# Will this change to a Trainium2 kernel pass its check?

The kernel runs 3 model parts in a row (falcon3, mt5d, qwen306) on the 8 cores of one Trainium2 chip. It is written with Tile and Bass and kept as a source tree under src/, which a build step joins into one file. The check builds it, runs it in the instruction-level simulator with the race detector on, and compares the outputs with a reference. The source before the change passes.

## The change

~~~diff
--- a/src/common/arena.py
+++ b/src/common/arena.py
@@ -15,7 +15,8 @@
     placed = []
     def apart(a, b):
         first, then = (a, b) if a.last < b.first else (b, a)
-        return first.last < then.first and (not slack or first.until + slack * first.margin <= then.since)
+        margin = first.margin if first.margin > 5 else first.margin * slack
+        return first.last < then.first and first.until + margin <= then.since
     for b in sorted(bufs, key=lambda b: (-b.bytes, b.first)):
         at = 0
         for o in sorted((o for o in placed if not apart(o, b)), key=lambda o: o.offset):
@@ -30,10 +31,10 @@
     for b in used:
         b.first, b.last = spans[b.name]
         b.since, b.until = clock[b.first], clock[b.last]
-        b.margin = 15.0 if b.name in lent else 3.0
+        b.margin = 12.0 if b.name in lent else 3.0
         if b.name in loaded:
             b.margin = 0.0
-    for slack in (1.0, 0.8, 0.6, 0.4, 0.2, 0.0):
+    for slack in (1.5, 1.0, 0.6, 0.3, 0.0):
         if solve(used, slack) <= SBUF_BYTES:
             return {b.name: b for b in used}
     raise AssertionError(f"SBUF plan needs {solve(used)} of {SBUF_BYTES} bytes")
--- a/src/falcon3/attention.py
+++ b/src/falcon3/attention.py
@@ -22,6 +22,6 @@
         mm_group(nc, mix[:, e, :], [(v[:, k, e, :], sb[f"f_pt{h}"][:, k, :]) for k in range(h + 1)])
     nc.scalar.copy(sb[f"f_mix{h}"][:], mix[:].rearrange("p e t -> p (e t)"))
     exchange.gather(env, f"mix{h}", sb[f"f_mix{h}"][:])
-    env.weaver.signal(f"mix{h}", 5.0)
+    env.weaver.signal(f"mix{h}", 5.5)
     yield 0.4, 0
 
--- a/src/falcon3/config.py
+++ b/src/falcon3/config.py
@@ -9,8 +9,7 @@
 FIRST = 16
 SEND = (2 * H + H + 2 * FIRST, 2 * H + H)
 class Block:
-    def __init__(self, name, t0, n, banks):
-        self.name, self.t0, self.n, self.banks = name, t0, n, banks
-        self.half, self.at = t0 // H, t0 % H
-BLOCKS = (Block("a", 0, 128, (3, 4)), Block("b", 128, 64, (0, 1)), Block("c", 192, 64, (0, 1)))
+    def __init__(self, name, half, banks):
+        self.name, self.half, self.banks, self.t0, self.n = name, half, banks, half * H, H
+BLOCKS = (Block("a", 0, (3, 4)), Block("b", 1, (0, 1)))
 
--- a/src/falcon3/ffn.py
+++ b/src/falcon3/ffn.py
@@ -20,7 +20,7 @@
         yield 0, 0.4
 def hidden(env, b, i, grain):
     nc, sb = env.nc, env.sb
-    x = sb[f"f_h{b.half}"][:, :, b.at : b.at + b.n]
+    x = sb[f"f_h{b.half}"]
     ps = env.ps.tile([128, 4, b.n], F32, b.banks[i % 2], "gu")
     for j in range(4):
         w, m = ("f_wg", "f_wu")[j // 2] + str(i // 2), (2 * i + j % 2) % 4
@@ -45,9 +45,8 @@
             (nc.vector.tensor_copy if i % 2 else nc.scalar.copy)(y[:, 4 * i : 4 * i + 4, :], ps[:])
         yield cost(c.HT, b.n), 0
 def block(env, b, grain=16, after_tiles=None, after_hidden=None):
-    if b.at == 0:
-        yield f"x1{b.half}"
-        yield from normed(env, b.half)
+    yield f"x1{b.half}"
+    yield from normed(env, b.half)
     for i in range(c.HT // 2):
         yield f"loaded:f_wu{i // 2}1"
         if i >= 2:
--- a/src/falcon3/output.py
+++ b/src/falcon3/output.py
@@ -10,7 +10,7 @@
     exchange.open(env, f"y0g_{b.name}", f"f_y0all_{b.name}")
     own = sb[f"f_y0_{b.name}"]
     y = sum8(env, sb[f"f_yall_{b.name}"], 128, 2 * b.n, 2, "y0")
-    x1 = sb[f"f_res{b.half}"][:, :, b.at : b.at + b.n]
+    x1 = sb[f"f_res{b.half}"][:]
     nc.vector.tensor_tensor(own[:].rearrange("p (m t) -> p m t", m=2), y[:].rearrange("p (m t) -> p m t", m=2), x1, ALU.add)
     exchange.gather(env, f"y0g_{b.name}", own[:])
     env.weaver.signal(f"y0g_{b.name}", 5.5)
--- a/src/falcon3/tasks.py
+++ b/src/falcon3/tasks.py
@@ -44,7 +44,9 @@
     qkv.rope(env, acc, 1)
     yield 0, 2.0
     yield from attention.attend(env, 1)
+    env.weaver.signal("attended")
 def project(env, h):
+    yield "attended"
     yield f"mix{h}"
     yield from oproj.project(env, h)
     if h == 0:
--- a/src/mt5d/attention.py
+++ b/src/mt5d/attention.py
@@ -106,7 +106,7 @@
     sb, s_ = env.sb, b.name
     exchange.open(env, f"m0_{s_}", f"m_mixall0_{s_}")
     if b.split:
-        x0 = sb[b.x0][:, 0:3, :].rearrange("p r (m t) -> p (r m) t", m=2)
+        x0 = sb[b.x0][:, 0:3, :].rearrange("p r (m t) -> p (r m) t", m=2)[:, :, 0 : b.n]
     else:
         x0 = sb[b.x0][:]
     yield from normed(env, b, x0, "mt5d_g_a", bank)
--- a/src/qwen306/cache.py
+++ b/src/qwen306/cache.py
@@ -24,7 +24,6 @@
 def keys(env, bank):
     nc, sb = env.nc, env.sb
     for half in range(2):
-        env.stream.open(f"keys{half}")
         yield f"loaded:q_kn{half}"
         for b in range(0, 8, 2):
             ps = env.ps.tile([128, 2, c.ST, 128], BF16, bank, "kT")
--- a/src/qwen306/plan.py
+++ b/src/qwen306/plan.py
@@ -48,7 +48,7 @@
 def loads(env):
     add, ins = env.stream.add, env.ins
     for b in range(2):
-        add(f"q_kn{b}", cache(ins["qwen306_k_past"])[:, b * 8 : b * 8 + 8], f"keys{b}")
+        add(f"q_kn{b}", cache(ins["qwen306_k_past"])[:, b * 8 : b * 8 + 8], "keys")
     for buf, name in (("q_wq", "w_q"), ("q_wk", "w_k"), ("q_wv", "w_v")):
         add(buf, tiles(ins, name), "qwen")
     for b in range(2):
--- a/src/schedule.py
+++ b/src/schedule.py
@@ -19,20 +19,20 @@
     cache.prepare(env)
 def gate_qwen(env):
     env.stream.open("qwen")
-def ffns(env):
-    yield from ffn.block(env, f.BLOCKS[1], grain=8)
-    yield from ffn.block(env, f.BLOCKS[2], grain=8, after_hidden=gate_qwen)
 def first_block(env):
     exchange.open(env, "s0", "m_firstall")
-    yield from ffn.block(env, f.BLOCKS[0], after_tiles=m_tasks.send_first)
-def outputs(env, b):
-    yield from output.reduce(env, b)
-    yield from output.store(env, b)
+    yield from ffn.block(env, f.BLOCKS[0], after_tiles=m_tasks.send_first, after_hidden=gate_keys)
+def gate_keys(env):
+    env.stream.open("keys")
+def keys(env):
+    yield "loaded:q_kn0"
+    cache.rope_matrix(env)
+    yield from cache.keys(env, 2)
 def play(env):
     f_plan.loads(env)
     m_plan.loads(env)
     q_plan.loads(env)
-    a, b, c = f.BLOCKS
+    a, b = f.BLOCKS
     env.weaver.run([
         ("front", f_tasks.front(env, early)),
         ("project0", f_tasks.project(env, 0)),
@@ -41,18 +41,15 @@
         ("short", m_tasks.short(env, 6)),
         ("qwen306", q_tasks.chain(env, 6)),
         ("memory", memory.task(env, 2)),
-        ("ffns", ffns(env)),
-        ("keys", q_keys(env)),
-        ("y0_a", outputs(env, a)),
-        ("y0_b", outputs(env, b)),
+        ("reduce_a", output.reduce(env, a)),
+        ("reduce_b", output.reduce(env, b)),
+        ("ffn_b", ffn.block(env, b, grain=8, after_hidden=gate_qwen)),
+        ("keys", keys(env)),
         ("block_a", m_tasks.block(env, m.BLOCKS["a"], 3)),
         ("block_b", m_tasks.block(env, m.BLOCKS["b"], 3)),
-        ("y0_c", outputs(env, c)),
+        ("store_a", output.store(env, a)),
+        ("store_b", output.store(env, b)),
     ])
-def q_keys(env):
-    yield "loaded:m_wd"
-    cache.rope_matrix(env)
-    yield from cache.keys(env, 2)
 def run(tc, ins, outs):
     with tc.manual_schedule():
         environment.perform(tc, ins, outs, all_bufs(), DECLARED, play)
~~~

## Review

The change merges falcon3 blocks b and c, changes arena margins, and reorders weaver tasks. How does src/common/arena.py decide which buffers may share bytes, and what do since, until and margin mean?

~~~text
$ cat -n src/common/arena.py | sed -n '1,53p'
1	from concourse import mybir
2	SBUF_BYTES = 207 * 1024
3	BANK = 2048
4	F32, BF16 = mybir.dt.float32, mybir.dt.bfloat16
5	WIDTH = {F32: 4, BF16: 2}
6	class Buf:
7	    def __init__(self, name, shape, dtype):
8	        self.name, self.shape, self.dtype = name, list(shape), dtype
9	        size = WIDTH[dtype]
10	        for n in shape[1:]:
11	            size *= n
12	        self.bytes = -(-size // 32) * 32
13	        self.offset = self.first = self.last = self.since = self.until = self.margin = None
14	def solve(bufs, slack=0.0):
15	    placed = []
16	    def apart(a, b):
17	        first, then = (a, b) if a.last < b.first else (b, a)
18	        return first.last < then.first and (not slack or first.until + slack * first.margin <= then.since)
19	    for b in sorted(bufs, key=lambda b: (-b.bytes, b.first)):
20	        at = 0
21	        for o in sorted((o for o in placed if not apart(o, b)), key=lambda o: o.offset):
22	            if at + b.bytes <= o.offset:
23	                break
24	            at = max(at, o.offset + o.bytes)
25	        b.offset = at
26	        placed.append(b)
27	    return max(b.offset + b.bytes for b in placed)
28	def place(bufs, spans, clock, lent, loaded):
29	    used = [b for b in bufs if b.name in spans]
30	    for b in used:
31	        b.first, b.last = spans[b.name]
32	        b.since, b.until = clock[b.first], clock[b.last]
33	        b.margin = 15.0 if b.name in lent else 3.0
34	        if b.name in loaded:
35	            b.margin = 0.0
36	    for slack in (1.0, 0.8, 0.6, 0.4, 0.2, 0.0):
37	        if solve(used, slack) <= SBUF_BYTES:
38	            return {b.name: b for b in used}
39	    raise AssertionError(f"SBUF plan needs {solve(used)} of {SBUF_BYTES} bytes")
40	class Arena:
41	    def __init__(self, pool, plan):
42	        self.pool, self.plan, self.tiles = pool, plan, {}
43	    def __getitem__(self, name):
44	        if name not in self.tiles:
45	            b = self.plan[name]
46	            self.tiles[name] = self.pool.tile(b.shape, b.dtype, name=name, offset=b.offset)
47	        return self.tiles[name]
48	class Banks:
49	    def __init__(self, pool):
50	        self.pool, self.count = pool, 0
51	    def tile(self, shape, dtype, bank, name="ps"):
52	        self.count += 1
53	        return self.pool.tile(list(shape), dtype, name=f"{name}_{self.count}", offset=bank * BANK)
~~~

The arena lets two buffers share bytes when one span ends before the other begins and, at a nonzero slack, the clock gap also covers the scaled margin; the change keeps the 12.0 margin of lent buffers that are not loaded at every slack. In src/common/weave.py, how do the task order, signals and time costs decide which task advances next, and what happens when no task can advance?

~~~text
$ cat -n src/common/weave.py | sed -n '1,52p'
1	class Weaver:
2	    def __init__(self, env):
3	        self.env, self.now, self.step, self.events, self.log, self.taken = env, 0.0, 0, {}, [], set()
4	    def signal(self, name, delay=0.0):
5	        assert name not in self.events, name
6	        self.events[name] = None
7	        self._raised.append((name, delay))
8	    def unlock(self, name):
9	        self.taken.remove(name)
10	    def spawn(self, generator):
11	        self._spawned.append(generator)
12	    def ready_at(self, task):
13	        at = task["at"]
14	        if task["need"] is not None and task["need"].startswith("lock:"):
15	            at = float("inf") if task["need"][5:] in self.taken else at
16	        elif task["need"] is not None:
17	            when = self.events.get(task["need"])
18	            at = float("inf") if when is None else max(at, when)
19	        return at
20	    def run(self, tasks):
21	        live = [dict(name=name, gen=gen, at=0.0, need=None) for name, gen in tasks]
22	        while live:
23	            ready = [t for t in live if self.ready_at(t) <= self.now]
24	            if not ready:
25	                at = min(self.ready_at(t) for t in live)
26	                assert at < float("inf"), f"tasks wait for ever: {[(t['name'], t['need']) for t in live]}"
27	                self.now = at
28	                continue
29	            task = ready[0]
30	            if task["need"] is not None and task["need"].startswith("lock:"):
31	                self.taken.add(task["need"][5:])
32	            task["need"], self._raised, self._spawned = None, [], []
33	            self.step += 1
34	            self.env.begin(self.step)
35	            begun = self.now
36	            said = next(task["gen"], None)
37	            done = said is None
38	            said = said or (0.0, 0.0)
39	            if isinstance(said, str):
40	                task["need"] = said
41	            else:
42	                self.now += said[0]
43	                task["at"] = self.now + said[1]
44	            place = next((i for i, t in enumerate(live) if t is task), 0)
45	            for generator in self._spawned:
46	                live.insert(place, dict(name=task["name"] + "+", gen=generator, at=self.now, need=None))
47	            for name, delay in self._raised:
48	                self.events[name] = self.now + delay
49	            if done:
50	                live.remove(task)
51	            self.log.append((round(begun, 2), task["name"], said))
52	        return self.now
~~~

weave.py picks the first ready task and asserts if none can ever be ready. In src/common/stream.py, what does open do on a group name, and in what order are loads issued?

~~~text
$ cat -n src/common/stream.py | sed -n '1,27p'
1	RING = 8
2	RATE = 0.3e6
3	LATENCY = 2.5
4	class Stream:
5	    def __init__(self, env):
6	        self.env, self.waiting, self.count, self.free_at, self.loaded = env, [], 0, 0.0, set()
7	        self.ring = [env.tc.alloc_semaphore(f"stream{i}") for i in range(RING)]
8	    def add(self, name, source, gate="start"):
9	        self.waiting.append((name, source, gate))
10	    def open(self, gate):
11	        for name, source, g in self.waiting:
12	            if g == gate:
13	                self.issue(name, source)
14	        self.waiting = [w for w in self.waiting if w[2] != gate]
15	    def wait_for(self, name):
16	        sync = self.env.nc.sync
17	        sync.keepalive_nop([sync.lower_ap(self.env.sb[name][:])])
18	    def issue(self, name, source):
19	        env = self.env
20	        self.loaded.add(name)
21	        sem = self.ring[self.count % RING]
22	        self.count += 1
23	        tile = env.sb[name]
24	        with env.tc.tile_critical(done={(sem, 16): [tile]}):
25	            env.nc.sync.dma_start(out=tile[:], in_=source).then_inc(sem, 16)
26	        self.free_at = max(self.free_at, env.weaver.now) + env.sizes[name] * 128 / RATE
27	        env.weaver.events[f"loaded:{name}"] = self.free_at + LATENCY
~~~

open on a stream group issues its loads in the order they were added. Hazards to settle: shared bytes under new margins, banks 0, 1, 2 and 3 across tasks, and a gate opened too late. What yields and banks does src/falcon3/ffn.py have?

~~~text
$ cat -n src/falcon3/ffn.py | sed -n '1,67p'
1	from concourse import mybir
2	from src.common import exchange
3	from src.common.arena import F32
4	from src.common.gate import silu_gate
5	from src.common.norm import column_sums, inv_rms
6	from src.common.pe import cost, mm_group
7	from src.falcon3 import config as c
8	ALU = mybir.AluOpType
9	def normed(env, h):
10	    nc, sb = env.nc, env.sb
11	    x, r = sb[f"f_xall{h}"], sb[f"f_r{h}"]
12	    ps = env.ps.tile([128, c.H], F32, 2, "r")
13	    column_sums(env, ps[:], [x[:, core, 2 * c.H : 3 * c.H] for core in range(8)])
14	    inv_rms(env, r[:], ps[:], c.D)
15	    yield cost(8, c.H), 0.9
16	    for k in range(0, c.KT, 2):
17	        src = x[:, k // 2, 0 : 2 * c.H].rearrange("p (m t) -> p m t", m=2)
18	        row = r[:].unsqueeze(1).to_broadcast([128, 2, c.H])
19	        (nc.gpsimd if k % 6 == 4 else nc.vector).tensor_tensor(sb[f"f_h{h}"][:, k : k + 2, :], src, row, ALU.mult)
20	        yield 0, 0.4
21	def hidden(env, b, i, grain):
22	    nc, sb = env.nc, env.sb
23	    x = sb[f"f_h{b.half}"][:, :, b.at : b.at + b.n]
24	    ps = env.ps.tile([128, 4, b.n], F32, b.banks[i % 2], "gu")
25	    for j in range(4):
26	        w, m = ("f_wg", "f_wu")[j // 2] + str(i // 2), (2 * i + j % 2) % 4
27	        cols = slice(m * 128, (m + 1) * 128)
28	        for k in range(c.KT):
29	            nc.tensor.matmul(ps[:, j, :], lhsT=sb[f"{w}{k // 8}"][:, k % 8, cols], rhs=x[:, k, :], start=k == 0, stop=k == c.KT - 1)
30	            if (k + 1) % grain == 0:
31	                yield cost(grain, b.n), 0
32	    env.weaver.spawn(gate(env, b, i, ps))
33	def gate(env, b, i, ps):
34	    t = env.sb[f"f_t_{b.name}"][:, i % 2]
35	    yield from silu_gate(env, env.sb[f"f_hid_{b.name}"][:, 2 * i : 2 * i + 2, :], ps[:, 0:2, :], ps[:, 2:4, :], t, 2 * b.n)
36	    env.weaver.signal(f"hid_{b.name}{i}")
37	def down(env, b, i, grain):
38	    nc, sb = env.nc, env.sb
39	    hid = sb[f"f_hid_{b.name}"]
40	    y = sb[f"f_y_{b.name}"][:].rearrange("p r (m t) -> p (r m) t", m=2)
41	    ps = env.ps.tile([128, 4, b.n], F32, b.banks[i % 2], "down")
42	    for j in range(4):
43	        mm_group(nc, ps[:, j, :], [(sb[f"f_wd{i}"][:, k, j * 128 : j * 128 + 128], hid[:, k, :]) for k in range(c.HT)])
44	        if j == 3:
45	            (nc.vector.tensor_copy if i % 2 else nc.scalar.copy)(y[:, 4 * i : 4 * i + 4, :], ps[:])
46	        yield cost(c.HT, b.n), 0
47	def block(env, b, grain=16, after_tiles=None, after_hidden=None):
48	    if b.at == 0:
49	        yield f"x1{b.half}"
50	        yield from normed(env, b.half)
51	    for i in range(c.HT // 2):
52	        yield f"loaded:f_wu{i // 2}1"
53	        if i >= 2:
54	            yield f"hid_{b.name}{i - 2}"
55	        yield from hidden(env, b, i, grain)
56	    if after_hidden:
57	        after_hidden(env)
58	    exchange.open(env, f"y0s_{b.name}", f"f_yall_{b.name}")
59	    yield f"hid_{b.name}{c.HT // 2 - 1}"
60	    for i in range(4):
61	        yield f"loaded:f_wd{i}"
62	        yield from down(env, b, i, grain)
63	        if b.name == "a" and i == 1:
64	            yield 0, 0.3
65	            after_tiles(env)
66	    exchange.spread(env, f"y0s_{b.name}", env.sb[f"f_y_{b.name}"][:].rearrange("p r f -> p (r f)"))
67	    env.weaver.signal(f"y0s_{b.name}", 6.0)
~~~

In src/falcon3/output.py, what do reduce and store wait for, which banks do they use, and do they yield while a bank is held?

~~~text
$ cat -n src/falcon3/output.py | sed -n '1,29p'
1	from concourse import mybir
2	from src.common import exchange
3	from src.common.arena import BF16
4	from src.common.exchange import sum8
5	from src.common.pe import cost, transpose
6	ALU = mybir.AluOpType
7	def reduce(env, b):
8	    nc, sb = env.nc, env.sb
9	    yield f"y0s_{b.name}"
10	    exchange.open(env, f"y0g_{b.name}", f"f_y0all_{b.name}")
11	    own = sb[f"f_y0_{b.name}"]
12	    y = sum8(env, sb[f"f_yall_{b.name}"], 128, 2 * b.n, 2, "y0")
13	    x1 = sb[f"f_res{b.half}"][:, :, b.at : b.at + b.n]
14	    nc.vector.tensor_tensor(own[:].rearrange("p (m t) -> p m t", m=2), y[:].rearrange("p (m t) -> p m t", m=2), x1, ALU.add)
15	    exchange.gather(env, f"y0g_{b.name}", own[:])
16	    env.weaver.signal(f"y0g_{b.name}", 5.5)
17	    yield cost(8, 2 * b.n), 0
18	def store(env, b):
19	    nc, sb = env.nc, env.sb
20	    yield f"y0g_{b.name}"
21	    tiles = sb[f"f_y0all_{b.name}"][:].rearrange("p r (m t) -> p (r m) t", m=2)
22	    out = sb[f"f_out_{b.name}"]
23	    for i in range(2):
24	        ps = env.ps.tile([b.n, 8, 128], BF16, 2, "nat")
25	        for k in range(8):
26	            transpose(env, ps[:, k, :], tiles[:, i * 8 + k, :])
27	        (nc.scalar.copy if i else nc.vector.tensor_copy)(out[:, i * 1024 : (i + 1) * 1024], ps[:].rearrange("p k n -> p (k n)"))
28	        yield 8 * 0.06, 1.0
29	    nc.sync.dma_start(out=env.outs[0][b.t0 : b.t0 + b.n, :], in_=out[:])
~~~

In src/falcon3/tasks.py, where does the new attended signal sit, and can the task that raises it wait for something that project raises?

~~~text
$ cat -n src/falcon3/tasks.py | sed -n '1,53p'
1	from src.common import consts, exchange, gains
2	from src.falcon3 import attention, oproj, plan, prep, qkv
3	def front(env, extra):
4	    nc = env.nc
5	    env.stream.open("x")
6	    plan.load_small(env)
7	    nc.scalar.preload_act_table_set("natural_log_exp_and_others")
8	    consts.build(env)
9	    env.ranks()
10	    plan.load_own(env)
11	    gains.load(env)
12	    consts.causal(nc, env.sb["f_mask"][:], 128)
13	    extra(env)
14	    nc.vector.tensor_copy(env.sb["f_ga32"][:], env.sb["f_ga"][:])
15	    acc = qkv.accumulators(env)
16	    prep.transposed(env, 0)
17	    prep.transposed(env, 1)
18	    prep.squares(env, 0)
19	    prep.squares(env, 1)
20	    qkv.project(env, acc, 0)
21	    prep.transposed(env, 2)
22	    qkv.project(env, acc, 1)
23	    prep.transposed(env, 3)
24	    prep.squares(env, 2)
25	    prep.squares(env, 3)
26	    prep.stats(env)
27	    qkv.project(env, acc, 2)
28	    prep.tables(env)
29	    qkv.project(env, acc, 3)
30	    for h in range(2):
31	        exchange.open(env, f"mix{h}", f"f_mixall{h}")
32	        exchange.open(env, f"x1{h}", f"f_xall{h}")
33	    yield 14.0, 0
34	    qkv.rope(env, acc, 0)
35	    qkv.values(env, acc, 0)
36	    yield 2.2, 0
37	    at = attention.attend(env, 0)
38	    yield next(at)
39	    env.rank_pe()
40	    qkv.values(env, acc, 1)
41	    prep.own(env)
42	    gains.build(env, 7)
43	    yield from at
44	    qkv.rope(env, acc, 1)
45	    yield 0, 2.0
46	    yield from attention.attend(env, 1)
47	def project(env, h):
48	    yield f"mix{h}"
49	    yield from oproj.project(env, h)
50	    if h == 0:
51	        env.stream.wait_for("f_xall0")
52	        env.stream.open("ffn")
53	        env.stream.open("mt5d")
~~~

In src/qwen306/plan.py, which gates hold the loads, and does any other load there carry the gate name keys?

~~~text
$ cat -n src/qwen306/plan.py | sed -n '1,61p'
1	from src.common.arena import BF16, F32, Buf
2	from src.qwen306 import config as c
3	def bufs():
4	    w = [
5	        Buf("q_kn0", [128, 8, c.ST, 128], BF16),
6	        Buf("q_kn1", [128, 8, c.ST, 128], BF16),
7	        Buf("q_kT0", [128, 8, c.PAST], BF16),
8	        Buf("q_kT1", [128, 8, c.PAST], BF16),
9	        Buf("q_v0", [128, 8, c.ST, 128], BF16),
10	        Buf("q_v1", [128, 8, c.ST, 128], BF16),
11	        Buf("q_wq", [128, c.K, 256], BF16),
12	        Buf("q_wk", [128, c.K, 128], BF16),
13	        Buf("q_wv", [128, c.K, 128], BF16),
14	        Buf("q_wo", [128, c.G, c.D], BF16),
15	        Buf("q_wg", [128, c.K, c.OWN_FFN], BF16),
16	        Buf("q_wu", [128, c.K, c.OWN_FFN], BF16),
17	        Buf("q_wd", [128, c.KH, c.D], BF16),
18	    ]
19	    a = [
20	        Buf("q_rot", [128, 128], F32),
21	        Buf("q_rope", [128, 128], BF16),
22	        Buf("q_maskT", [c.B, 128], BF16),
23	        Buf("q_x", [128, c.K, c.B], BF16),
24	        Buf("q_h", [128, c.K, c.B], BF16),
25	        Buf("q_sq", [128, c.K, c.B], BF16),
26	        Buf("q_xg", [128, c.K, c.B], F32),
27	        Buf("q_r", [128, c.B], F32),
28	        Buf("q_r3", [128, 48], F32),
29	        Buf("q_sq3", [128, 48], F32),
30	        Buf("q_qk", [128, 48], BF16),
31	        Buf("q_vn", [c.B, 128], BF16),
32	        Buf("q_kx", [128, c.B], BF16),
33	        Buf("q_qb", [128, c.B, 32], BF16),
34	        Buf("q_qf", [128, 4, 32], BF16),
35	        Buf("q_stat", [128, 3], F32),
36	        Buf("q_p", [128, c.COLS], BF16),
37	        Buf("q_pt", [128, 5, 128], BF16),
38	        Buf("q_mix", [128, c.G, c.B], BF16),
39	        Buf("q_x1", [128, c.K, c.B], F32),
40	        Buf("q_th", [128, c.KH, c.B], F32),
41	        Buf("q_hid", [128, c.KH, c.B], BF16),
42	        Buf("q_y2", [128, c.K, c.B], BF16),
43	        Buf("q_out", [c.B, c.D], BF16),
44	    ]
45	    for i in range(2):
46	        a += [Buf(f"q_send{i}", [128, c.K, c.B], BF16), Buf(f"q_recv{i}", [128, 8, c.K * c.B], BF16)]
47	    return w + a
48	def loads(env):
49	    add, ins = env.stream.add, env.ins
50	    for b in range(2):
51	        add(f"q_kn{b}", cache(ins["qwen306_k_past"])[:, b * 8 : b * 8 + 8], f"keys{b}")
52	    for buf, name in (("q_wq", "w_q"), ("q_wk", "w_k"), ("q_wv", "w_v")):
53	        add(buf, tiles(ins, name), "qwen")
54	    for b in range(2):
55	        add(f"q_v{b}", cache(ins["qwen306_v_past"])[:, b * 8 : b * 8 + 8], "qwen")
56	    for buf, name in (("q_wo", "w_o"), ("q_wg", "w_gate"), ("q_wu", "w_up"), ("q_wd", "w_down")):
57	        add(buf, tiles(ins, name), "qwen")
58	def tiles(ins, name):
59	    return ins["qwen306_" + name].rearrange("(k p) n -> p k n", p=128)
60	def cache(past):
61	    return past.rearrange("b o (p s) e -> p (b o) s e", s=c.ST)
~~~

In lines 81 to 137 of src/mt5d/attention.py, how does the changed x0 meet its readers?

~~~text
$ cat -n src/mt5d/attention.py | sed -n '81,137p'
81	    yield 0, 0.3 + 0.002 * b.n
82	def project_mix(env, b, i, w, x, out, bank):
83	    nc, sb = env.nc, env.sb
84	    mix = sb[f"m_mixall{i}_{b.name}"][:].rearrange("p (g h) (m t) -> p g m h t", h=2, m=2)
85	    halves = 2 if b.split else 1
86	    for i, (lo, hi) in enumerate(b.groups):
87	        y = env.ps.tile([128, hi - lo, b.n], F32, bank + i, "o")
88	        for d in range(lo, hi):
89	            cols = slice(d * 128, (d + 1) * 128)
90	            target = y[:, d - lo, :].rearrange("p (h t) -> p h t", h=halves)
91	            mm_group(nc, target, [(sb[f"{w}{m}"][:, g, cols], mix[:, g, m, 0:halves]) for m in range(2) for g in range(c.G)])
92	        nc.vector.tensor_tensor(out[:, lo:hi, :], y[:], x[:, lo:hi, :], ALU.add)
93	        yield cost(8 * (hi - lo), b.n), 0
94	def self_mix(env, b, bank):
95	    nc, sb, s_ = env.nc, env.sb, b.name
96	    yield project_self(env, b, bank), 0.6
97	    s = scores(env, b, sb[b.keys_buf][:, :, 0 : b.keys], b.keys, bank)
98	    yield 0.4, 0.2
99	    neg, stat, p, mask = (sb[f"{name}_{s_}"] for name in ("m_neg", "m_stat", "m_ps", "m_mask"))
100	    window = env.ds((1 - env.half_dve) * b.w, b.keys) if b.split else slice(0, b.keys)
101	    for i, rows in enumerate(slot_rows(b)):
102	        out, part = p[rows, i, 0 : b.keys], s[rows, i, :]
103	        yield from masked_softmax(env, out, part, mask[rows, window], neg[rows, i, :], stat[rows, i, :], b.keys)
104	    yield from mixed(env, b, 0, p, [sb[v][:] for v in b.values], bank)
105	def self_attention(env, b, bank):
106	    sb, s_ = env.sb, b.name
107	    exchange.open(env, f"m0_{s_}", f"m_mixall0_{s_}")
108	    if b.split:
109	        x0 = sb[b.x0][:, 0:3, :].rearrange("p r (m t) -> p (r m) t", m=2)
110	    else:
111	        x0 = sb[b.x0][:]
112	    yield from normed(env, b, x0, "mt5d_g_a", bank)
113	    yield "loaded:m_wv"
114	    yield from banks_of(env, b, self_mix(env, b, bank))
115	    yield "loaded:m_wo1"
116	    yield from projected(env, b, 0, "m_wo", x0, sb[f"m_x1_{s_}"][:], bank)
117	def cross_mix(env, b, bank):
118	    nc, sb, s_ = env.nc, env.sb, b.name
119	    ps = env.ps.tile([128, 2, b.w], F32, bank, "q")
120	    query_groups(env, b, "m_wcq", ps)
121	    take_queries(env, b, ps[:])
122	    yield cost(12, b.w), 0.4
123	    s = scores(env, b, sb["m_kc"], c.S, bank)
124	    yield 0.7 + 0.7 * b.slots, 0.2
125	    stat, p = sb[f"m_stat_{s_}"], sb[f"m_pc_{s_}"]
126	    for i, rows in enumerate(slot_rows(b)):
127	        yield from softmax(env, p[rows, i, :], s[rows, i, :], stat[rows, 2 + i, :], c.S)
128	    yield from mixed(env, b, 1, p, [sb["m_vc"][:, k, :] for k in range(c.SK)], bank)
129	def cross_attention(env, b, bank):
130	    sb, s_ = env.sb, b.name
131	    exchange.open(env, f"m1_{s_}", f"m_mixall1_{s_}")
132	    yield from normed(env, b, sb[f"m_x1_{s_}"][:], "mt5d_g_c", bank)
133	    yield "loaded:m_wcq"
134	    yield "memory"
135	    yield from banks_of(env, b, cross_mix(env, b, bank))
136	    yield "loaded:m_wco1"
137	    yield from projected(env, b, 1, "m_wco", sb[f"m_x1_{s_}"], sb[f"m_x2_{s_}"][:], bank)
~~~

In src/mt5d/config.py, what are b.split, b.x0 and b.n?

~~~text
$ grep -rnE . src/mt5d/config.py
1:D, HEAD, FFN, S = 768, 64, 2048, 640
2:K = D // 128
3:G = 4
4:HW = 192
5:TILES = (0, 64)
6:HEADS = ((0, 0), (0, 64), (1, 64))
7:OWN_FFN = FFN // 8
8:SCALE = 0.125
9:SK = S // 128
10:class Block:
11:    def __init__(self, name, t0, n, w, x0, keys_buf):
12:        self.name, self.t0, self.n, self.w, self.x0, self.keys_buf = name, t0, n, w, x0, keys_buf
13:        self.keys = t0 + n
14:        self.split = w < n
15:        self.slots = 1 + (w == 64)
16:        self.rows = ((0, 0, 64), (0, 64, 64), (1, 64, 64)) if w == 64 else ((0, 0, 64), (0, 64, 32), (0, 96, 32))
17:        self.values = ["m_v_" + name] if t0 == 0 else ["m_v_a", "m_v_" + name]
18:        self.pad = 128 * len(self.values)
19:        self.part = n // 8
20:        self.groups = ((0, 4), (4, 6)) if self.split else ((0, 6),)
21:BLOCKS = {
22:    "s": Block("s", 0, 16, 16, "m_x0_s", "m_k_s"),
23:    "a": Block("a", 0, 128, 64, "f_y0all_a", "m_k"),
24:    "b": Block("b", 128, 64, 32, "f_y0all_b", "m_k"),
25:}
~~~

mt5d blocks a and b take their x0 from falcon3's f_y0all_a and f_y0all_b; with the change, block b's 64 tokens are a slice of 128; open hazards remain SBUF size with earlier q_kn loads, and banks 0 to 3. In src/qwen306/cache.py, in what bank and with what yields do keys and rope_matrix run, and which buffers do they read?

~~~text
$ grep -rnE . src/qwen306/cache.py
1:from concourse import mybir
2:from src.common import consts, gains
3:from src.common.arena import BF16
4:from src.common.pe import transpose
5:from src.qwen306 import config as c
6:ALU = mybir.AluOpType
7:def prepare(env):
8:    nc, sb = env.nc, env.sb
9:    rot = sb["q_rot"][:]
10:    consts.diagonal(nc, rot, 128, -1.0, ahead=-64)
11:    nc.gpsimd.affine_select(out=rot, in_=rot, pattern=[[-1, 128]], compare_op=ALU.not_equal, fill=1.0, base=64, channel_multiplier=1)
12:    nc.gpsimd.memset(sb["q_maskT"][:], 0.0)
13:    nc.gpsimd.affine_select(
14:        out=sb["q_maskT"][:], in_=sb["q_maskT"][:], pattern=[[-4, 4], [-1, 16], [0, 2]],
15:        compare_op=ALU.is_equal, fill=consts.OFF, base=0, channel_multiplier=1,
16:    )
17:    nc.gpsimd.memset(sb["q_qb"][:], 0.0)
18:    nc.gpsimd.memset(sb["q_qf"][:], 0.0)
19:def rope_matrix(env):
20:    nc, sb = env.nc, env.sb
21:    cos, sin = gains.of(env, "qwen306_cos"), gains.of(env, "qwen306_sin")
22:    nc.vector.tensor_scalar(sb["q_rot"][:], sb["q_rot"][:], sin, None, ALU.mult)
23:    nc.vector.scalar_tensor_tensor(sb["q_rope"][:], sb["ident32"][:], cos, sb["q_rot"][:], ALU.mult, ALU.add)
24:def keys(env, bank):
25:    nc, sb = env.nc, env.sb
26:    for half in range(2):
27:        env.stream.open(f"keys{half}")
28:        yield f"loaded:q_kn{half}"
29:        for b in range(0, 8, 2):
30:            ps = env.ps.tile([128, 2, c.ST, 128], BF16, bank, "kT")
31:            for i in range(2):
32:                for s in range(c.ST):
33:                    transpose(env, ps[:, i, s, :], sb[f"q_kn{half}"][:, b + i, s, :])
34:            for i, copy in enumerate((nc.vector.tensor_copy, nc.scalar.copy)):
35:                copy(sb[f"q_kT{half}"][:, b + i, :], ps[:, i].rearrange("p s e -> p (s e)"))
36:            yield 8 * 0.06, 0.9
37:    env.weaver.signal("keys")
~~~

In src/common/norm.py, does the norm flatten its input x, which for block b is now a strided slice of 64 out of 128 tokens?

~~~text
$ grep -rnE . src/common/norm.py
1:from concourse import mybir
2:from src.common.pe import cost
3:ALU = mybir.AluOpType
4:ACT = mybir.ActivationFunctionType
5:AX = mybir.AxisListType
6:F32 = mybir.dt.float32
7:def inv_rms(env, out, ssq, width):
8:    nc = env.nc
9:    nc.scalar.activation(out, ssq, ACT.Ln, bias=env.sb["eps"][:], scale=1.0 / width)
10:    nc.scalar.activation(out, out, ACT.Exp, scale=-0.5)
11:def column_sums(env, out, parts):
12:    for i, part in enumerate(parts):
13:        env.nc.tensor.matmul(out, lhsT=env.sb["ones"][:], rhs=part, start=i == 0, stop=i == len(parts) - 1)
14:def apply_norm(env, out, xg, r, K, T):
15:    env.nc.vector.tensor_tensor(out, xg, r.unsqueeze(1).to_broadcast([128, K, T]), ALU.mult)
16:def norm(env, out, x, gain, K, T, width, tmp, bank):
17:    nc = env.nc
18:    nc.scalar.activation(tmp["sq"], x, mybir.ActivationFunctionType.Square)
19:    nc.vector.tensor_tensor(tmp["xg"], x, gain.unsqueeze(2).to_broadcast([128, K, T]), ALU.mult)
20:    yield 0, 0.3 + K * T / 1200
21:    ps = env.ps.tile([128, T], F32, bank, "norm")
22:    column_sums(env, ps[:], [tmp["sq"][:, k, :] for k in range(K)])
23:    inv_rms(env, tmp["r"], ps[:], width)
24:    yield cost(K, T), 0.65 + T / 600
25:    apply_norm(env, out, tmp["xg"], tmp["r"], K, T)
26:    yield 0, 0.25 + K * T / 900
~~~

Those lines showed that norm.py never flattens x, that keys, reduce, store and normed each empty bank 2 before a yield, and that banks 0 and 1 go to ffn_b. SBUF size stays open. In src/falcon3/oproj.py, what does project leave live, what does it signal and with which bank, now that it waits for attended?

~~~text
$ cat -n src/falcon3/oproj.py | sed -n '1,26p'
1	from concourse import mybir
2	from src.common import exchange, gains
3	from src.common.arena import F32
4	from src.common.pe import cost, mm_group
5	from src.falcon3 import config as c
6	ALU = mybir.AluOpType
7	ACT = mybir.ActivationFunctionType
8	def project(env, h):
9	    nc, sb = env.nc, env.sb
10	    y = env.ps.tile([128, 2, c.H], F32, 4 + h, "o")
11	    mix = sb[f"f_mixall{h}"][:].rearrange("p r (e t) -> p r e t", e=2)
12	    for m in range(2):
13	        cols = slice(m * 128, (m + 1) * 128)
14	        mm_group(nc, y[:, m, :], [(sb["f_wo"][:, r, e, cols], mix[:, r, e, :]) for r in range(8) for e in range(2)])
15	    x1, sq, send = sb[f"f_res{h}"], sb[f"f_sq{h}"], sb[f"f_send{h}"]
16	    nc.vector.tensor_tensor(x1[:], y[:], sb["f_xown"][:, :, h * c.H : (h + 1) * c.H], ALU.add)
17	    gain = gains.of(env, "falcon3_g_m")
18	    nc.scalar.activation(sq[:], x1[:], ACT.Square)
19	    for m in range(2):
20	        nc.vector.tensor_scalar(send[:, m * c.H : (m + 1) * c.H], x1[:, m, :], gain[:, m : m + 1], None, ALU.mult)
21	    nc.vector.tensor_tensor(send[:, 2 * c.H : 3 * c.H], sq[:, 0, :], sq[:, 1, :], ALU.add)
22	    if h == 0:
23	        nc.gpsimd.tensor_copy(send[:, 3 * c.H :].rearrange("p (m t) -> p m t", m=2), x1[:, :, 0 : c.FIRST])
24	    exchange.gather(env, f"x1{h}", send[:])
25	    env.weaver.signal(f"x1{h}", 6.5)
26	    yield cost(32, c.H), 1.2
~~~

oproj.py uses bank 4 or 5 within one step. The guard on lent sources and the exact SBUF total stay open. Does the changed kernel build, run without a race, and match the reference?

## Verdict

1. The change merges falcon3 blocks b and c, opens both q_kn loads at the end of ffn_a's hidden phase, splits reduce from store, delays project until "attended", and alters arena margins.
2. Shared bytes: arena line 18 formerly let slack 0.0 drop every margin; the new rule keeps 12.0 for lent buffers that are not loaded. The guard on a broadcast source was not read, so it stays open, and likely holds.
3. SBUF size: q_kn0 and q_kn1 ([128, 8, c.ST, 128] in BF16 each) now start while f_wg and f_wu may be live. The placement was not computed; it likely fits. This weighs most.
4. Banks: normed, reduce, store and keys empty bank 2 before each yield. Banks 0 and 1 go to ffn_b, whose x11 comes from project, behind "attended".
5. Waits: front raises "attended" after attend(env, 1); project raises nothing that the lines of front await. Loads, then keys, follow the one open("keys"). Whether falcon3's attention.py awaits another event was not read; likely not.
6. Values: mt5d block b has n = 64 and takes 0:64 of f_y0all_b's 128 tokens; norm.py and project_mix take strided slices.
7. Ring: stream.py is unchanged; its count was not traced and stays open. The outcome is likely a pass.

Forecast: passes.

## The check

~~~text
tile_stack_falcon3_mt5d_qwen306.py: 37 modules, 1501 lines
Relative error of output 0 in the simulator: 4.362e-03
Relative error of output 1 in the simulator: 7.114e-03
Relative error of output 2 in the simulator: 7.183e-03
1 passed
~~~

## What the pass rests on

The check passed with relative errors of 4.362e-03, 7.114e-03 and 7.183e-03, without saying why. ffn.py lines 24 to 31 hold a PSUM tile in b.banks across yields, so the banks of block a and of the merged block b carry weight once ffn_a and ffn_b interleave. Which banks does the changed src/falcon3/config.py give to blocks a and b?

~~~text
$ cat -n src/falcon3/config.py | sed -n '1,15p'
1	T, D, HEAD, FFN = 256, 2048, 256, 8192
2	H = 128
3	OWN = D // 8
4	OWN_FFN = FFN // 8
5	KT = D // 128
6	HT = OWN_FFN // 128
7	CHUNK = 512
8	ROOT_SCALE = 0.25
9	FIRST = 16
10	SEND = (2 * H + H + 2 * FIRST, 2 * H + H)
11	class Block:
12	    def __init__(self, name, half, banks):
13	        self.name, self.half, self.banks, self.t0, self.n = name, half, banks, half * H, H
14	BLOCKS = (Block("a", 0, (3, 4)), Block("b", 1, (0, 1)))
~~~

In src/common/pe.py, what cost does the weaver charge for a group of matmuls?

~~~text
$ cat -n src/common/pe.py | sed -n '1,8p'
1	def mm_group(nc, out, pairs):
2	    pairs = list(pairs)
3	    for i, (lhsT, rhs) in enumerate(pairs):
4	        nc.tensor.matmul(out, lhsT=lhsT, rhs=rhs, start=i == 0, stop=i == len(pairs) - 1)
5	def transpose(env, out, in_, rows=128, ident="ident"):
6	    env.nc.tensor.transpose(out, in_, env.sb[ident][0:rows, 0:rows])
7	def cost(count, n, clock=1.95):
8	    return count * max(0.031, n / clock / 1000 + 0.004)
~~~

config.py line 14 gives block a banks 3 and 4 and block b banks 0 and 1; pe.py line 8 makes hidden of block b 64 matmuls of 0.0696, about 4.5 in all, split by grain 8. ffn_a stands before ffn_b in the list and can cut in there. Does the kernel still build when block b takes the banks of block a?

The separate banks of the blocks let ffn_a and ffn_b interleave. hidden at ffn.py lines 24 to 31 keeps its tile over yields, and ffn_a, earlier in the task list, can resume inside it when a load arrives. With banks 3 and 4 for both, a matmul of ffn_a would write a tile on a bank that ffn_b still fills. At that point hidden of ffn_b still has matmuls into the older tile to issue, and gate (lines 33 to 35) has yet to use it. The build should then stop with a deadlock.

~~~diff
--- a/src/falcon3/config.py
+++ b/src/falcon3/config.py
@@ -11,5 +11,5 @@
 class Block:
     def __init__(self, name, half, banks):
         self.name, self.half, self.banks, self.t0, self.n = name, half, banks, half * H, H
-BLOCKS = (Block("a", 0, (3, 4)), Block("b", 1, (0, 1)))
+BLOCKS = (Block("a", 0, (3, 4)), Block("b", 1, (3, 4)))
 
~~~

Deadlock at the build, likely: Tile's scheduler reports a tile slot or release wait, with a "gu" or "down" PSUM tile of bank 3 or 4 waiting behind instructions written later on the tensor engine; no simulator run starts.

~~~text
tile_stack_falcon3_mt5d_qwen306.py: 37 modules, 1501 lines
E   concourse.bass_interp.DeadlockException: Deadlock detected!
E   Tile q_kn0_1219 (needed by I-3652, InstRemoteWaitInc from src/common/stream.py:24) is waiting for a slot of tag 'offset=8192 bytes=8192 bufs=1 align_bytes=32' of pool 'arena' (bufs=1); live tiles on the bytes of that tag's free slots: f_h0_821.
E   Tile gu_27_1083 (needed by I-1084, InstMatmult from src/falcon3/ffn.py:29) is waiting for a slot of tag 'offset=6144 bytes=2048 bufs=1 align_bytes=32' of pool 'banks' (bufs=1); all of that tag's slots are held by gu_25_990.
E   If the tiles on a line above must be live at the same time, raise bufs= for their tag or give some of them another tag.
E   If tiles on the same bytes must be live at the same time, give one of them other bytes, for example with offset= or a larger ring window.
Core 0 deadlocked waiting for tile slot q_kn0_1219 (space=SB, bytes=1048576, tag=Some("offset=8192 bytes=8192 bufs=1 align_bytes=32_arena_97")) in I-3652
Core 0 deadlocked waiting for tile slot gu_27_1083 (space=PSUM, bytes=262144, tag=Some("offset=6144 bytes=2048 bufs=1 align_bytes=32_banks_100")) in I-1084
(cores stuck: [0]; every core's waits and its program are in check.log)
1 failed
~~~

## Why

In src/falcon3/config.py the change keeps PSUM banks 3 and 4 for block a and gives the merged block b the banks 0 and 1 of the old b and c. In src/falcon3/ffn.py, hidden keeps its "gu" tile across yields, so another task may run before that tile is finished. With only b's banks changed to 3 and 4, the build deadlocked in Tile's scheduler: gu_27_1083, at offset 6144 (bank 3), waited for the slot held by gu_25_990; the message does not name their blocks. q_kn0_1219 also waited, for bytes of f_h0_821. The run bears out the separate banks; it does not isolate the arena margins, the "attended" wait or the moved q_kn loads.

In these runs, the two falcon3 FFN tasks passed with banks apart from each other, and the build deadlocked when both had banks 3 and 4.

Read before the verdict: src/common/arena.py:1-53, src/common/weave.py:1-52, src/common/stream.py:1-27, src/falcon3/ffn.py:1-67, src/falcon3/output.py:1-29, src/falcon3/tasks.py:1-53, src/qwen306/plan.py:1-61, src/mt5d/attention.py:81-137, src/falcon3/oproj.py:1-26.
